# Will this change to a Trainium2 kernel pass its check?

The kernel runs 3 model parts in a row (whispd, granmoe, helium) on the 8 cores of one Trainium2 chip. It is written with Tile and Bass and kept as a source tree under src/, which a build step joins into one file. The check builds it, runs it in the instruction-level simulator with the race detector on, and compares the outputs with a reference. The source before the change passes.

## The change

~~~diff
--- a/src/common/stream.py
+++ b/src/common/stream.py
@@ -1,17 +1,21 @@
-RING = 8
+RING, TRICKLE = 8, 2
 class Load:
-    def __init__(self, name, dst, src, after=()):
-        self.name, self.dst, self.src, self.after = name, dst, src, after
+    def __init__(self, name, dst, src, after=(), trickle=False):
+        self.name, self.dst, self.src, self.after, self.trickle = name, dst, src, after, trickle
 def slot(k, i):
     return k.sem(f"stream.{i % RING}")
-def issue(k, loads, first):
-    for i, load in enumerate(loads, first):
+def complete(k, engine, i):
+    engine.wait_ge(slot(k, i), 16 * (i // RING + 1))
+def issue(k, loads):
+    for i, load in enumerate(loads):
         for name, count in load.after:
             k.sp.wait_ge(k.sem(name), count)
-        if i >= RING:
-            k.sp.wait_ge(slot(k, i), 16 * (i // RING))
+        ahead = i - (TRICKLE if load.trickle else RING)
+        if ahead >= 0:
+            complete(k, k.sp, ahead)
+        if load.trickle and i >= RING:
+            complete(k, k.sp, i - RING)
         k.sp.dma_start(out=load.dst, in_=load.src).then_inc(slot(k, i), 16)
 def need(k, engine, index, name):
-    i = index[name]
-    engine.wait_ge(slot(k, i), 16 * (i // RING + 1))
+    complete(k, engine, index[name])
 
--- a/src/granmoe/experts.py
+++ b/src/granmoe/experts.py
@@ -6,22 +6,24 @@
 from src.common.transpose import turn
 from src.granmoe import tokens
 from src.granmoe.config import EXPERTS
-BLOCK = (0, 0, 2, 2, 2, 2, 6, 6)
+from src.granmoe.loads import TRICKLE
+def block(e, matrix, slot):
+    return slot // 2 * 2 if (e, matrix) in TRICKLE else (0, 0, 2, 2, 2, 2, 6, 6)[slot]
 def products(k, e, slots, index):
     t, ring, order = k.t, e % 2, tokens.ORDER
-    begun = {BLOCK[slot] for slot in order[: order.index(slots[0])]}
+    seen = {(w, block(e, w, slot)) for w in ("wg", "wu") for slot in order[: order.index(slots[0])]}
     for slot in slots:
         if e == 0:
             tokens.ready(k, k.pe, slot)
         for w, bank, done, used in (("wg", 4, "moe.g", "moe.silu"), ("wu", 6, "moe.u", "moe.hid")):
             if slot == order[0] and e >= 2:
                 wait(k, k.pe, (used, e - 1))
-            if BLOCK[slot] not in begun:
-                need(k, k.pe, index, f"{w}{e}.{BLOCK[slot]}")
+            if (w, block(e, w, slot)) not in seen:
+                need(k, k.pe, index, f"{w}{e}.{block(e, w, slot)}")
+                seen.add((w, block(e, w, slot)))
             last = k.pe.matmul(k.ps[bank + ring][:, :], lhsT=t.h_m[:, slot, :], rhs=getattr(t, f"{w}{e}")[:, slot, :], start=slot == order[0], stop=slot == order[-1], skip_group_check=True)
             if slot == order[-1]:
                 last.then_inc(k.sem(done), 1)
-        begun.add(BLOCK[slot])
 def hidden(k, e):
     t, ring = k.t, e % 2
     wait(k, k.act, ("moe.g", e + 1), ("moe.hid", max(e - 1, 0)), ("moe.rs", 2))
--- a/src/granmoe/loads.py
+++ b/src/granmoe/loads.py
@@ -4,18 +4,18 @@
     gain = k.ins["granmoe_g_m"]
     rows = [(k.t.moe_gain_in[:, s : s + n], gain[f : f + 128 * n].rearrange("(p c) -> p c", c=n)) for s, f, n in BLOCKS]
     return rows + [(k.t.gates[:], k.ins["granmoe_gates"][:, :])]
-GATES = {
-    (2, "wu"): [("heads2", 32), ("heads2.left", 32)],
-    (3, "wu"): [("y0", 48)],
-}
+GATES = {(2, "wu"): [("heads2", 32), ("heads2.left", 32)]}
+TRICKLE = ((2, "wg"), (3, "wg"), (3, "wu"))
 def weights(k):
     out = []
     for e in range(EXPERTS):
         for short, name in (("wg", "gate"), ("wu", "up")):
-            src, dst = k.ins["granmoe_w_" + name], getattr(k.t, f"{short}{e}")
+            src, dst, trickle = k.ins["granmoe_w_" + name], getattr(k.t, f"{short}{e}"), (e, short) in TRICKLE
             for s, f, n in BLOCKS:
-                after = GATES.get((e, short), ()) if s == 0 else ()
-                out.append(Load(f"{short}{e}.{s}", dst[:, s : s + n, :], src[e, f : f + 128 * n, :].rearrange("(p c) n -> p c n", c=n), after))
-        out.append(Load(f"wd{e}", getattr(k.t, f"wd{e}")[:], k.ins["granmoe_w_down"][e].rearrange("(p c) n -> p c n", c=4), GATES.get((e, "wd"), ())))
-    return out
+                rows, step = src[e, f : f + 128 * n, :].rearrange("(p c) n -> p c n", c=n), 2 if trickle else n
+                for c in range(0, n, step):
+                    after = GATES.get((e, short), ()) if s + c == 0 else ()
+                    out.append(Load(f"{short}{e}.{s + c}", dst[:, s + c : s + c + step, :], rows[:, c : c + step, :], after, trickle))
+        out.append(Load(f"wd{e}", getattr(k.t, f"wd{e}")[:], k.ins["granmoe_w_down"][e].rearrange("(p c) n -> p c n", c=4)))
+    return out[:-1], out[-1:]
 
--- a/src/main.py
+++ b/src/main.py
@@ -15,11 +15,11 @@
     slab, banks = arena.slab(nc)
     with slab, banks as psum:
         k = Context(tc, ins, psum, shared.PLACES + whispd_plan.PLACES + granmoe_plan.PLACES + helium_plan.PLACES)
-        with tc.tile_critical(name="stack"):
+        with tc.tile_critical(name="stack", no_gpsimd_drain=True):
             schedule.emit(k)
         y0, y1, y2 = outs
-        nc.sync.dma_start(out=y0[0:128, :], in_=k.t.y0[:])
-        nc.sync.dma_start(out=y0[128:192, :], in_=k.t.y0_rest[:])
+        nc.sync.dma_start(out=y2[:, :], in_=k.t.y2[:].rearrange("b r c -> b (r c)"))
+        nc.scalar.dma_start(out=y0[0:128, :], in_=k.t.y0[:])
         nc.sync.dma_start(out=y1[:, :], in_=k.t.y1[:])
-        nc.sync.dma_start(out=y2[:, :], in_=k.t.y2[:].rearrange("b r c -> b (r c)"))
+        nc.scalar.dma_start(out=y0[128:192, :], in_=k.t.y0_rest[:])
 
--- a/src/schedule.py
+++ b/src/schedule.py
@@ -1,4 +1,5 @@
 from src.common import consts, exchange, stream, tables, vectors, warm
+from src.common.order import wait
 from src.granmoe import combine, experts
 from src.granmoe import loads as granmoe_loads
 from src.granmoe import tokens as granmoe_tokens
@@ -8,8 +9,8 @@
 from src.helium import tokens as helium_tokens
 from src.whispd import biases, cross_attn, cross_kv, cross_q, handover, loads, mlp, norms, out_proj, qkv, self_attn
 def emit(k):
-    experts_weights, (projections, rest) = granmoe_loads.weights(k), helium_loads.weights(k)
-    every = loads.weights(k) + experts_weights[:-1] + projections + experts_weights[-1:] + rest
+    (experts_weights, last_down), (projections, rest) = granmoe_loads.weights(k), helium_loads.weights(k)
+    every = loads.weights(k) + experts_weights + projections + last_down + rest
     index = {load.name: i for i, load in enumerate(every)}
     enter(k, every)
     whispd(k, index)
@@ -18,14 +19,12 @@
     settle(k)
 def enter(k, every):
     vectors.fetch(k, k.sp, "kv", loads.group(k, "kv"))
-    vectors.fetch(k, k.act, "qkv", loads.group(k, "qkv"))
-    vectors.fetch(k, k.act, "gain", loads.group(k, "gain"))
-    stream.issue(k, every, 0)
+    stream.issue(k, every)
     tables.logs(k)
     k.locate()
     consts.emit(k)
     exchange.meet(k)
-    for name in ("cross", "mlp"):
+    for name in ("gain", "qkv", "cross", "mlp"):
         vectors.fetch(k, k.pool, name, loads.group(k, name))
     vectors.fetch(k, k.pool, "granmoe", granmoe_loads.vectors(k))
     vectors.fetch(k, k.pool, "helium", helium_loads.vectors(k))
@@ -33,9 +32,10 @@
     t = k.t
     k.pe.wait_ge(k.sem("consts.pool"), 1)
     warm.spin(k, 40)
-    norms.enter(k, index)
-    biases.emit(k)
-    qkv.seed(k)
+    wait(k, k.pe, ("vec.kv", 32), ("consts.dve", 2))
+    norms.statistics(k, index)
+    biases.emit(k, 0)
+    norms.enter(k)
     cross_kv.turned(k, 0, index)
     cross_kv.lifted(k, 0)
     for i in range(cross_kv.OWN):
@@ -46,6 +46,10 @@
         cross_kv.copies(k, i)
         if i == 0:
             norms.turn_in(k)
+        if i == 2:
+            k.pe.wait_ge(k.sem("vec.qkv"), 48)
+            qkv.seed(k)
+            biases.emit(k, 1)
         if i in (3, 5):
             cross_kv.piece(k, i // 4)
     qkv.emit(k, index)
@@ -62,7 +66,7 @@
     norms.other_gains(k)
     cross_q.seed(k)
     warm.spin(k, 24)
-    out_proj.project(k, "heads", index, "wo", t.mix_all)
+    out_proj.project(k, "heads", index, "wo", 2, t.mix_all)
     norms.before_cross(k, meanwhile=lambda: warm.spin(k, 30))
     cross_q.emit(k, index)
     out_proj.seed_bias(k)
@@ -72,7 +76,7 @@
     mlp.seed(k)
     warm.spin(k, 30, bank=3)
     consts.emit_folds(k)
-    out_proj.project(k, "heads2", index, "wco", t.mix_all2)
+    out_proj.project(k, "heads2", index, "wco", 6, t.mix_all2)
     norms.before_mlp(k, meanwhile=lambda: warm.spin(k, 30, bank=3))
     tables.gelu(k)
     mlp.up(k, index)
--- a/src/whispd/biases.py
+++ b/src/whispd/biases.py
@@ -2,23 +2,17 @@
 from src.common.matmul import row
 from src.common.order import wait
 from src.whispd.config import B_CK, B_CV, B_K, B_V, E
-def emit(k):
-    t, ps, ones = k.t, k.ps, k.t.ones
-    wait(k, k.pe, ("vec.kv", 32), ("vec.qkv", 48), ("consts.dve", 2))
-    for n, first in enumerate((B_CK, B_K)):
-        for h in range(3):
-            at = E if h == 1 else 0
-            last = row(k.pe, ps[6][at : at + E, 3 * n + h : 3 * n + h + 1], t.rows[0:1, first + h * E : first + h * E + E], ones[0:1, 0:1], opens=n == 0 and h < 2)
-    last.then_inc(k.sem("bias.pe"), 1)
-    for n, first in enumerate((B_CV, B_V)):
-        last = row(k.pe, ps[5][:, 192 * n : 192 * n + 192], ones[0:1, 0:128], t.rows[0:1, first : first + 192], opens=n == 0)
-    last.then_inc(k.sem("bias.pe"), 1)
-    wait(k, k.dve, ("bias.pe", 1))
-    by_column = ps[6][:, 0:6].rearrange("p (n h) -> p n h", n=2)
-    k.dve.tensor_copy(out=t.k_bias[0:E, :, 0:3:2], in_=by_column[0:E, :, 0:3:2]).then_inc(k.sem("bias.dve"), 1)
-    k.dve.tensor_copy(out=t.k_bias[E : 2 * E, :, 1], in_=by_column[E : 2 * E, :, 1]).then_inc(k.sem("bias.dve"), 1)
-    wait(k, k.dve, ("bias.pe", 2))
-    k.dve.tensor_copy(out=t.v_bias[:], in_=ps[5][:, 0:384].rearrange("p (n c) -> p n c", n=2)).then_inc(k.sem("bias.dve"), 1)
+def emit(k, n):
+    t, bank, ones = k.t, k.ps[5 + n], k.t.ones
+    first_k, first_v = ((B_CK, B_CV), (B_K, B_V))[n]
+    for h in range(3):
+        at = E if h == 1 else 0
+        row(k.pe, bank[at : at + E, 192 + h : 193 + h], t.rows[0:1, first_k + h * E : first_k + h * E + E], ones[0:1, 0:1], opens=h < 2)
+    row(k.pe, bank[:, 0:192], ones[0:1, 0:128], t.rows[0:1, first_v : first_v + 192], opens=True).then_inc(k.sem("bias.pe"), 1)
+    wait(k, k.dve, ("bias.pe", n + 1))
+    k.dve.tensor_copy(out=t.k_bias[0:E, n, 0:3:2], in_=bank[0:E, 192:195:2]).then_inc(k.sem("bias.dve"), 1)
+    k.dve.tensor_copy(out=t.k_bias[E : 2 * E, n, 1:2], in_=bank[E : 2 * E, 193:194]).then_inc(k.sem("bias.dve"), 1)
+    k.dve.tensor_copy(out=t.v_bias[:, n, :], in_=bank[:, 0:192]).then_inc(k.sem("bias.dve"), 1)
 def keys_out(k, out, bank, n, width, sem):
     t, dve = k.t, k.dve
     both = bank[0:E, 0 : 2 * width].rearrange("e (h r) -> e h r", h=2)
--- a/src/whispd/loads.py
+++ b/src/whispd/loads.py
@@ -17,9 +17,9 @@
 }
 def group(k, name):
     return [vector(k, v) for v in GROUPS[name]]
-def _rows(k, dst, name, pieces=1, after=()):
+def _rows(k, dst, name, pieces=1, after=(), trickle=False):
     w, src, n = getattr(k.t, dst), k.ins["whispd_" + name].rearrange("(p c) n -> p c n", c=6), 6 // pieces
-    return [Load(f"{dst}.{i}", w[:, n * i : n * i + n, :], src[:, n * i : n * i + n, :], after if i == 0 else ()) for i in range(pieces)]
+    return [Load(f"{dst}.{i}", w[:, n * i : n * i + n, :], src[:, n * i : n * i + n, :], after if i == 0 else (), trickle) for i in range(pieces)]
 def weights(k):
     mem = k.ins["whispd_mem"].rearrange("(i p) d -> p i d", p=128)
     down = k.ins["whispd_w_down"].rearrange("(m p) n -> p m n", p=128)
@@ -36,8 +36,8 @@
         *_rows(k, "wv", "w_v"),
         *_rows(k, "wo", "w_o", 2),
         *_rows(k, "wcq", "w_cq"),
-        *_rows(k, "wco", "w_co", 2),
-        *_rows(k, "wup", "w_up", 2),
+        *_rows(k, "wco", "w_co", 6, trickle=True),
+        *_rows(k, "wup", "w_up", 6, trickle=True),
         *[Load(f"wdown.{i}", k.t.wdown[:, 3 * i : 3 * i + 3, :], down[:, 3 * i : 3 * i + 3, :], heads if i == 0 else ()) for i in range(2)],
     ]
 
--- a/src/whispd/mlp.py
+++ b/src/whispd/mlp.py
@@ -16,7 +16,7 @@
     return k.ps[4 + m // 3][:, m % 3 * 96 : m % 3 * 96 + 96]
 def up(k, index):
     t = k.t
-    for i in range(2):
+    for i in (4, 5):
         need(k, k.pe, index, f"wup.{i}")
     for m in range(6):
         for c in ORDER:
--- a/src/whispd/norms.py
+++ b/src/whispd/norms.py
@@ -5,12 +5,14 @@
 from src.whispd.out_proj import residual
 def _of(k, first):
     return k.t.gains[:, first : first + 6]
-def enter(k, index):
+def _tiles(k):
+    return [[(k.t.x[:, i, lo : lo + 384], lo, []) for lo in (0, 384)] for i in range(2)]
+def statistics(k, index):
+    need(k, k.dve, index, "x")
+    prenorm.statistics(k, "ln_a", _tiles(k))
+def enter(k):
     t = k.t
-    need(k, k.dve, index, "x")
-    tiles = [[(t.x[:, i, lo : lo + 384], lo, []) for lo in (0, 384)] for i in range(2)]
-    prenorm.statistics(k, "ln_a", tiles)
-    prenorm.normalize(k, "ln_a", tiles)
+    prenorm.normalize(k, "ln_a", _tiles(k))
     k.dve.wait_ge(k.sem("vec.gain"), 32)
     k.dve.tensor_copy(out=t.gains[:, 0:12], in_=t.gains_in[:, 0:12]).then_inc(k.sem("gains.dve"), 1)
     k.dve.wait_ge(k.sem("gains.dve"), 1)
--- a/src/whispd/out_proj.py
+++ b/src/whispd/out_proj.py
@@ -20,10 +20,10 @@
 def gather(k, name, src, out, after):
     wait(k, k.pool, after)
     exchange.within_half(k, name, lambda g, member: (out[32 * g : 32 * g + 32].rearrange("p j q -> p (j q)"), src[:]))
-def project(k, name, index, weights, mixed):
+def project(k, name, index, weights, pieces, mixed):
     w = getattr(k.t, weights)
-    for i in range(2):
-        need(k, k.pe, index, f"{weights}.{i}")
+    need(k, k.pe, index, f"{weights}.{pieces - 2}")
+    need(k, k.pe, index, f"{weights}.{pieces - 1}")
     exchange.landed(k, k.pe, name, 32)
     for bank, lo, hi in HALVES:
         chain(k.pe, k.ps[bank][0:ROWS, 0 : hi - lo], [(mixed[:, j, :], w[:, j, lo:hi]) for j in range(6)]).then_inc(k.sem(name + ".pe"), 1)
--- a/src/whispd/qkv.py
+++ b/src/whispd/qkv.py
@@ -31,7 +31,7 @@
     both = ps[4][0:E, 0:384].rearrange("e (h q) -> e h q", h=2)
     k.act.copy(out=t.queries[0:E, 0:3:2, :], in_=both[:, :, mine]).then_inc(act, 1)
     k.act.copy(out=t.queries[0:E, 1, :], in_=ps[4][E : 2 * E, mine]).then_inc(act, 1)
-    k.dve.wait_ge(k.sem("qkv.pe"), 2)
+    wait(k, k.dve, ("qkv.pe", 2), ("bias.dve", 6))
     biases.keys_out(k, t.keys[0:E], ps[2], 1, 192, dve)
     k.dve.wait_ge(k.sem("qkv.pe"), 3)
     by_head = lambda ap, j: ap.rearrange("r (j h e) -> r j h e", j=j, h=3)
~~~

## Review

The diff moves qkv.seed and the second half of biases.emit in src/schedule.py into the middle of the cross_kv loop and reorders the vector fetches. From that hunk: in what order do the bias work, qkv.seed and the cross_kv steps stand?

~~~text
$ cat -n src/schedule.py | sed -n '1,80p'
1	from src.common import consts, exchange, stream, tables, vectors, warm
2	from src.granmoe import combine, experts
3	from src.granmoe import loads as granmoe_loads
4	from src.granmoe import tokens as granmoe_tokens
5	from src.helium import attend, cache, fold, output
6	from src.helium import loads as helium_loads
7	from src.helium import qkv as helium_qkv
8	from src.helium import tokens as helium_tokens
9	from src.whispd import biases, cross_attn, cross_kv, cross_q, handover, loads, mlp, norms, out_proj, qkv, self_attn
10	def emit(k):
11	    experts_weights, (projections, rest) = granmoe_loads.weights(k), helium_loads.weights(k)
12	    every = loads.weights(k) + experts_weights[:-1] + projections + experts_weights[-1:] + rest
13	    index = {load.name: i for i, load in enumerate(every)}
14	    enter(k, every)
15	    whispd(k, index)
16	    granmoe(k, index)
17	    helium(k, index)
18	    settle(k)
19	def enter(k, every):
20	    vectors.fetch(k, k.sp, "kv", loads.group(k, "kv"))
21	    vectors.fetch(k, k.act, "qkv", loads.group(k, "qkv"))
22	    vectors.fetch(k, k.act, "gain", loads.group(k, "gain"))
23	    stream.issue(k, every, 0)
24	    tables.logs(k)
25	    k.locate()
26	    consts.emit(k)
27	    exchange.meet(k)
28	    for name in ("cross", "mlp"):
29	        vectors.fetch(k, k.pool, name, loads.group(k, name))
30	    vectors.fetch(k, k.pool, "granmoe", granmoe_loads.vectors(k))
31	    vectors.fetch(k, k.pool, "helium", helium_loads.vectors(k))
32	def whispd(k, index):
33	    t = k.t
34	    k.pe.wait_ge(k.sem("consts.pool"), 1)
35	    warm.spin(k, 40)
36	    norms.enter(k, index)
37	    biases.emit(k)
38	    qkv.seed(k)
39	    cross_kv.turned(k, 0, index)
40	    cross_kv.lifted(k, 0)
41	    for i in range(cross_kv.OWN):
42	        if i + 1 < cross_kv.OWN:
43	            cross_kv.turned(k, i + 1, index)
44	            cross_kv.lifted(k, i + 1)
45	        cross_kv.products(k, i, index)
46	        cross_kv.copies(k, i)
47	        if i == 0:
48	            norms.turn_in(k)
49	        if i in (3, 5):
50	            cross_kv.piece(k, i // 4)
51	    qkv.emit(k, index)
52	    self_attn.scores(k)
53	    warm.spin(k, 6)
54	    self_attn.maxima(k)
55	    self_attn.shift(k)
56	    warm.spin(k, 8)
57	    self_attn.mix(k)
58	    warm.spin(k, 8)
59	    self_attn.turned(k)
60	    out_proj.gather(k, "heads", t.mix_t, t.mix_all, ("self.dve", 5))
61	    out_proj.seed_x(k, index)
62	    norms.other_gains(k)
63	    cross_q.seed(k)
64	    warm.spin(k, 24)
65	    out_proj.project(k, "heads", index, "wo", t.mix_all)
66	    norms.before_cross(k, meanwhile=lambda: warm.spin(k, 30))
67	    cross_q.emit(k, index)
68	    out_proj.seed_bias(k)
69	    cross_attn.emit(k)
70	    cross_attn.finish(k)
71	    out_proj.gather(k, "heads2", t.mix_t2, t.mix_all2, ("cross.mix_t", 1))
72	    mlp.seed(k)
73	    warm.spin(k, 30, bank=3)
74	    consts.emit_folds(k)
75	    out_proj.project(k, "heads2", index, "wco", t.mix_all2)
76	    norms.before_mlp(k, meanwhile=lambda: warm.spin(k, 30, bank=3))
77	    tables.gelu(k)
78	    mlp.up(k, index)
79	    mlp.quarter(k)
80	    tables.logs(k)
~~~

It gave the order: biases.emit and qkv.seed stood before cross_kv.turned(k, 0), and the changed second half lands after products(2) and copies(2). Following cross_kv from that loop: which banks do turned, lifted, products and copies use, and with which waits?

~~~text
$ cat -n src/whispd/cross_kv.py | sed -n '1,70p'
1	from src.common import exchange
2	from src.common.kinds import ADD
3	from src.common.matmul import chain
4	from src.common.order import wait
5	from src.common.stream import need
6	from src.common.transpose import turn
7	from src.whispd import biases
8	from src.whispd.config import E, HEADS
9	from src.whispd.qkv import pair_and_third
10	OWN = 6
11	PIECES = ((0, 4), (4, 6))
12	def turned(k, i, index):
13	    t = k.t
14	    need(k, k.pe, index, f"mem.{(0, 1, 1, 3, 3, 3)[i]}")
15	    wait(k, k.pe, ("kv.mem_t", i))
16	    turn(k.pe, [(k.pb[7][:, c * 128 : c * 128 + 128], t.mem[:, i, c:768:6]) for c in range(6)], t.ident).then_inc(k.sem("kv.turned"), 1)
17	def lifted(k, i):
18	    t = k.t
19	    wait(k, k.act, ("kv.turned", i + 1), ("kv.pe", max(i - 1, 0)))
20	    k.act.copy(out=t.mem_t[:, i % 2], in_=k.pb[7][:, 0:768].rearrange("p (c r) -> p c r", c=6)).then_inc(k.sem("kv.mem_t"), 1)
21	def products(k, i, index):
22	    t, ps, mem_t = k.t, k.ps[5 + i % 2], k.t.mem_t[:, i % 2]
23	    if i == 0:
24	        need(k, k.pe, index, "wck.0")
25	        need(k, k.pe, index, "wcv.0")
26	        wait(k, k.pe, ("bias.dve", 3))
27	    wait(k, k.pe, ("kv.out", max(3 * i - 3, 0)), ("kv.mem_t", i + 1))
28	    for n, (out, cols) in enumerate(pair_and_third(ps, 128)):
29	        chain(k.pe, out, [(t.wck[:, c, cols], mem_t[:, c, :]) for c in range(6)], opens=n == 0)
30	    chain(k.pe, ps[:, 256:448], [(mem_t[:, c, :], t.wcv[:, c, :]) for c in range(6)]).then_inc(k.sem("kv.pe"), 1)
31	def copies(k, i):
32	    t, ps, out = k.t, k.ps[5 + i % 2], k.sem("kv.out")
33	    wait(k, k.dve, ("kv.pe", i + 1))
34	    biases.keys_out(k, t.keys_c[0:E, i], ps, 0, 128, out)
35	    by_head = lambda ap: ap.rearrange("r (h e) -> r h e", h=HEADS)
36	    k.dve.tensor_tensor(out=t.values_c[:, i, :, 0:E], in0=by_head(ps[:, 256:448]), in1=by_head(t.v_bias[:, 0, :]), op=ADD).then_inc(out, 1)
37	def piece(k, n):
38	    t, (lo, hi) = k.t, PIECES[n]
39	    wait(k, k.pool, ("kv.out", 3 * hi))
40	    flat = lambda ap: ap.rearrange("p i h e -> p (i h e)")
41	    exchange.across_halves(k, f"kv.in{n}", [
42	        (flat(t.keys_c[0:E, OWN + lo : OWN + hi]), flat(t.keys_c[0:E, lo:hi])),
43	        (flat(t.values_c[:, OWN + lo : OWN + hi]), flat(t.values_c[:, lo:hi])),
44	    ])
~~~

Products use bank 5 + i%2, products(3) waits kv.out 6 (copies(1)), and biases.emit(k, 1) lands on bank 6 between copies(2) and products(3). The diff hunk puts qkv.seed just before it: does seed or anything in qkv.py make PE wait for copies(1), or touch bank 6?

~~~text
$ cat -n src/whispd/qkv.py | sed -n '1,50p'
1	from src.common.kinds import ADD, ds
2	from src.common.matmul import chain, row
3	from src.common.order import wait
4	from src.common.stream import need
5	from src.whispd import biases
6	from src.whispd.config import B_Q, E, ROWS
7	def pair_and_third(bank, n):
8	    return ((bank[:, 0:n], slice(0, 2 * E)), (bank[0:E, n : 2 * n], slice(2 * E, 3 * E)))
9	def seed(k):
10	    wait(k, k.pe, ("vec.qkv", 48), ("consts.dve", 2))
11	    for i, (out, cols) in enumerate(pair_and_third(k.ps[4], 192)):
12	        row(k.pe, out, k.t.rows[0:1, B_Q + cols.start : B_Q + cols.stop], k.t.ones[0:1, 0:192], opens=i == 0)
13	def emit(k, index):
14	    t, ps, pe = k.t, k.ps, k.pe
15	    done = k.sem("qkv.pe")
16	    wait(k, pe, ("ln_a.lo", 3), ("ln_a.hi", 3))
17	    for bank, name in ((4, "wq"), (2, "wk")):
18	        need(k, pe, index, name + ".0")
19	        for i, (out, cols) in enumerate(pair_and_third(ps[bank], 192)):
20	            last = chain(pe, out, [(getattr(t, name)[:, c, cols], t.h_t[:, c, :]) for c in range(6)], opens=bank == 2 and i == 0)
21	        last.then_inc(done, 1)
22	    need(k, pe, index, "wv.0")
23	    for j in range(2):
24	        last = chain(pe, ps[3][0:ROWS, j * 192 : j * 192 + 192], [(t.h_t[:, c, j * 96 : j * 96 + 96], t.wv[:, c, :]) for c in range(6)], opens=j == 0)
25	    last.then_inc(done, 1)
26	    copies(k)
27	def copies(k):
28	    t, ps, act, dve = k.t, k.ps, k.sem("qkv.act"), k.sem("qkv.dve")
29	    k.act.wait_ge(k.sem("qkv.pe"), 1)
30	    mine = ds(k.at.act_rows, 96)
31	    both = ps[4][0:E, 0:384].rearrange("e (h q) -> e h q", h=2)
32	    k.act.copy(out=t.queries[0:E, 0:3:2, :], in_=both[:, :, mine]).then_inc(act, 1)
33	    k.act.copy(out=t.queries[0:E, 1, :], in_=ps[4][E : 2 * E, mine]).then_inc(act, 1)
34	    k.dve.wait_ge(k.sem("qkv.pe"), 2)
35	    biases.keys_out(k, t.keys[0:E], ps[2], 1, 192, dve)
36	    k.dve.wait_ge(k.sem("qkv.pe"), 3)
37	    by_head = lambda ap, j: ap.rearrange("r (j h e) -> r j h e", j=j, h=3)
38	    wide = by_head(t.v_bias[0:ROWS, 1, :], 1).broadcast_to([ROWS, 2, 3, E])
39	    k.dve.tensor_tensor(out=t.values[:, :, :, 0:E], in0=by_head(ps[3][0:ROWS, 0:384], 2), in1=wide, op=ADD).then_inc(dve, 1)
~~~

From the helper names in biases.py and cross_kv.py: where are row, wait, chain and turn defined, and what else touches kv.out, bias.dve or bias.pe?

~~~text
$ grep -rnE 'kv\.out|bias\.dve|bias\.pe|def row|def wait|def chain|def turn|no_gpsimd_drain|biases\.|k_bias|v_bias' src
src/schedule.py:37:    biases.emit(k)
src/common/transpose.py:1:def turn(pe, blocks, ident):
src/common/order.py:1:def wait(k, engine, *conditions):
src/common/matmul.py:1:def chain(pe, out, pairs, opens=False):
src/common/matmul.py:6:def row(pe, out, ones, bias, opens=False):
src/whispd/cross_attn.py:15:        wait(k, k.pe, ("cq.act", 2), ("kv.out", 18))
src/whispd/cross_attn.py:32:def row_copy(k, h):
src/whispd/cross_kv.py:12:def turned(k, i, index):
src/whispd/cross_kv.py:26:        wait(k, k.pe, ("bias.dve", 3))
src/whispd/cross_kv.py:27:    wait(k, k.pe, ("kv.out", max(3 * i - 3, 0)), ("kv.mem_t", i + 1))
src/whispd/cross_kv.py:32:    t, ps, out = k.t, k.ps[5 + i % 2], k.sem("kv.out")
src/whispd/cross_kv.py:34:    biases.keys_out(k, t.keys_c[0:E, i], ps, 0, 128, out)
src/whispd/cross_kv.py:36:    k.dve.tensor_tensor(out=t.values_c[:, i, :, 0:E], in0=by_head(ps[:, 256:448]), in1=by_head(t.v_bias[:, 0, :]), op=ADD).then_inc(out, 1)
src/whispd/cross_kv.py:39:    wait(k, k.pool, ("kv.out", 3 * hi))
src/whispd/biases.py:12:    last.then_inc(k.sem("bias.pe"), 1)
src/whispd/biases.py:15:    last.then_inc(k.sem("bias.pe"), 1)
src/whispd/biases.py:16:    wait(k, k.dve, ("bias.pe", 1))
src/whispd/biases.py:18:    k.dve.tensor_copy(out=t.k_bias[0:E, :, 0:3:2], in_=by_column[0:E, :, 0:3:2]).then_inc(k.sem("bias.dve"), 1)
src/whispd/biases.py:19:    k.dve.tensor_copy(out=t.k_bias[E : 2 * E, :, 1], in_=by_column[E : 2 * E, :, 1]).then_inc(k.sem("bias.dve"), 1)
src/whispd/biases.py:20:    wait(k, k.dve, ("bias.pe", 2))
src/whispd/biases.py:21:    k.dve.tensor_copy(out=t.v_bias[:], in_=ps[5][:, 0:384].rearrange("p (n c) -> p n c", n=2)).then_inc(k.sem("bias.dve"), 1)
src/whispd/biases.py:25:    wide = t.k_bias[0:E, n, 0:3:2].rearrange("e (h o) -> e h o", o=1).broadcast_to([E, 2, width])
src/whispd/biases.py:27:    dve.tensor_scalar(out=out[:, 1, :], in0=bank[E : 2 * E, 0:width], scalar1=t.k_bias[E : 2 * E, n, 1:2], scalar2=None, op0=ADD).then_inc(sem, 1)
src/whispd/plan.py:21:    ("k_bias", [128, 2, 3], F32),
src/whispd/plan.py:22:    ("v_bias", [128, 2, 192], BF16),
src/whispd/self_attn.py:58:def turned(k):
src/whispd/qkv.py:35:    biases.keys_out(k, t.keys[0:E], ps[2], 1, 192, dve)
src/whispd/qkv.py:38:    wide = by_head(t.v_bias[0:ROWS, 1, :], 1).broadcast_to([ROWS, 2, 3, E])
src/whispd/norms.py:18:def turn_in(k):
src/granmoe/tokens.py:14:def turned(k):
src/granmoe/experts.py:31:def turned(k, e):
src/helium/attend.py:26:def turned(k):
~~~

qkv.seed waits only vec.qkv 48 and consts.dve 2, and the grep shows no kv.out wait beside cross_kv.py and cross_attn.py. From the row definition it pointed to in src/common: do matmul.row or matmul.chain hide any further wait?

~~~text
$ grep -rnE . src/common/matmul.py
1:def chain(pe, out, pairs, opens=False):
2:    last = None
3:    for i, (lhs_t, rhs) in enumerate(pairs):
4:        last = pe.matmul(out, lhsT=lhs_t, rhs=rhs, start=opens and i == 0, stop=i == len(pairs) - 1, skip_group_check=True)
5:    return last
6:def row(pe, out, ones, bias, opens=False):
7:    return chain(pe, out, [(ones, bias)], opens)
8:def split(width, piece=512):
9:    return [(a, min(width, a + piece)) for a in range(0, width, piece)]
~~~

The earlier grep placed def wait at src/common/order.py line 1, called by products, seed and biases.emit. From that result: does wait emit just one wait_ge per condition on the given engine, with no bookkeeping that would add an order between bank 6 users?

~~~text
$ grep -rnE . src/common/order.py
1:def wait(k, engine, *conditions):
2:    for name, count in conditions:
3:        engine.wait_ge(k.sem(name), count)
~~~

The grep listed norms.turn_in at src/whispd/norms.py line 18, emitted after copies(0) and so between products(0) and the new bias block, and the diff splits norms.enter. What do turn_in and enter wait on and signal, and could either make PE follow copies(1)?

~~~text
$ cat -n src/whispd/norms.py | sed -n '1,60p'
1	from src.common import prenorm
2	from src.common.order import wait
3	from src.common.stream import need
4	from src.whispd import config as c
5	from src.whispd.out_proj import residual
6	def _of(k, first):
7	    return k.t.gains[:, first : first + 6]
8	def enter(k, index):
9	    t = k.t
10	    need(k, k.dve, index, "x")
11	    tiles = [[(t.x[:, i, lo : lo + 384], lo, []) for lo in (0, 384)] for i in range(2)]
12	    prenorm.statistics(k, "ln_a", tiles)
13	    prenorm.normalize(k, "ln_a", tiles)
14	    k.dve.wait_ge(k.sem("vec.gain"), 32)
15	    k.dve.tensor_copy(out=t.gains[:, 0:12], in_=t.gains_in[:, 0:12]).then_inc(k.sem("gains.dve"), 1)
16	    k.dve.wait_ge(k.sem("gains.dve"), 1)
17	    k.act.wait_ge(k.sem("gains.dve"), 1)
18	def turn_in(k):
19	    t = k.t
20	    ready = [[("ln_a.dve", 8 + 2 * i), ("consts.pool", 1)] for i in range(2)]
21	    prenorm.transposed(k, "ln_a", 2, _of(k, c.GAIN_A), _of(k, c.BIAS_A), 2, t.h_t, ready)
22	def other_gains(k):
23	    wait(k, k.dve, ("vec.cross", 64), ("vec.mlp", 80))
24	    k.dve.tensor_copy(out=k.t.gains[:, 12:36], in_=k.t.gains_in[:, 12:36]).then_inc(k.sem("gains.dve"), 1)
25	    k.dve.wait_ge(k.sem("gains.dve"), 2)
26	    k.act.wait_ge(k.sem("gains.dve"), 2)
27	def before_cross(k, meanwhile):
28	    prenorm.residual(k, "ln_c", residual(k, "heads"), _of(k, c.GAIN_C), _of(k, c.BIAS_C), 2, k.t.h_t[:, :, 0:96], meanwhile)
29	def before_mlp(k, meanwhile):
30	    prenorm.residual(k, "ln_m", residual(k, "heads2"), _of(k, c.GAIN_M), _of(k, c.BIAS_M), 2, k.t.h_t[:, :, 0:96], meanwhile)
~~~

The order.wait and matmul helpers add no hidden wait, and turn_in hands ready conditions on ln_a.dve and consts.pool to prenorm.transposed and stands ahead of copies(1), so nothing read so far makes PE wait for copies(1) before the new bias block. The changed biases.emit also opens 0:192 after writing 192:195: what do the documents say of start flags, zero regions, and races?

~~~text
$ grep -rnE 'pending.?zero|zero.?region|[Rr]ace.?detect|vector.?clock|happens.before' docs
(library or docs, not printed)
~~~

The diff also drops the y0 48 gate on wu3 in src/granmoe/loads.py and adds a gpsimd drain option. From those hunks: where are the y0, wco and wup tiles placed?

~~~text
$ grep -rnE '"(wu[0-3]|wg[0-3]|wd[0-3]|y0|y0_rest|wco|wup|mix_all2|x|mem)"' src
src/schedule.py:75:    out_proj.project(k, "heads2", index, "wco", t.mix_all2)
src/schedule.py:119:    exchange.left_by_some(k, "y0", 64, handover.READERS)
src/schedule.py:120:    exchange.left_by_some(k, "y0_rest", 8, handover.OTHERS)
src/schedule.py:121:    exchange.at_root(k, ("y0_rest", 24), ("y1", 64))
src/whispd/handover.py:30:    exchange.to_all(k, "y0", _cut(k, t.y0, 0, READ))
src/whispd/handover.py:31:    exchange.to_root(k, "y0_rest", _cut(k, t.y0_rest, READ, 192))
src/whispd/plan.py:8:    ("mem", [128, 6, 768], BF16),
src/whispd/plan.py:13:    ("wco", [128, 6, 768], BF16),
src/whispd/plan.py:14:    ("wup", [128, 6, 768], BF16),
src/whispd/plan.py:25:    ("x", [96, 2, 768], BF16),
src/whispd/plan.py:47:    ("mix_all2", [128, 6, 96], BF16),
src/whispd/plan.py:49:    ("y0", [128, 768], BF16),
src/whispd/plan.py:52:OVER_X, _ = lay("state", AT["x"], [("probs_c", [128, 3, 12, 96], BF16)])
src/whispd/plan.py:53:OVER_PROBS, _ = lay("state", AT["x"], [("quarter_x", [96, 768], F32)])
src/whispd/plan.py:61:OVER_MEM, _ = lay("state", AT["mem_t"] + 1536, [("y0_rest", [64, 768], BF16)])
src/whispd/out_proj.py:9:    need(k, k.pe, index, "x")
src/whispd/loads.py:29:        Load("x", k.t.x[:], k.ins["whispd_x"].rearrange("(p r) d -> r p d", p=2)),
src/whispd/loads.py:39:        *_rows(k, "wco", "w_co", 2),
src/whispd/loads.py:40:        *_rows(k, "wup", "w_up", 2),
src/whispd/norms.py:10:    need(k, k.dve, index, "x")
src/granmoe/tokens.py:16:    exchange.landed(k, k.pe, "y0", 48)
src/granmoe/tokens.py:46:    exchange.landed(k, k.pool, "y0", 48)
src/granmoe/loads.py:9:    (3, "wu"): [("y0", 48)],
~~~

The documents grep pointed to docs/trainium-docs/memories/02-psum.md lines 105-206: a start flag clears has_written bits and not data, and two engines need an order per bank and quadrant. The y0 48 gate stays undecided. From the granmoe_plan named in main.py: where are wu3, wg2 and wg3 laid?

~~~text
$ cat -n src/granmoe/plan.py | sed -n '1,60p'
1	from src.common.arena import lay
2	from src.common.kinds import BF16, F32
3	from src.whispd import plan as before
4	EXPERTS, _ = lay("experts", 0, [(f"{n}{e}", [128, 4, 1024] if n == "wd" else [128, 8, 512], BF16) for e in range(4) for n in ("wg", "wu", "wd")])
5	CONSTS, CONSTS_END = lay("consts", before.CONSTS_END, [
6	    ("moe_gain_in", [128, 8], BF16),
7	    ("moe_gain", [128, 8], F32),
8	    ("gates", [128, 4], BF16),
9	    ("gated", [128, 4], F32),
10	    ("moe_squares", [128, 2], F32),
11	    ("moe_sum", [128, 1], F32),
12	    ("moe_rstd", [128, 1], F32),
13	])
14	LOW, LOW_END = lay("state", 0, [
15	    ("h_m", [128, 8, 128], BF16),
16	    ("eighth", [128, 1024], BF16),
17	    ("silu", [128, 2, 512], F32),
18	    ("hidden", [128, 2, 512], BF16),
19	    ("scratch", [128, 768], BF16),
20	])
21	assert LOW_END <= before.AT["keys_c"]
22	HIGH, HIGH_END = lay("state", before.AT["keys_c"], [
23	    ("hidden_t", [128, 2, 4, 128], BF16),
24	    ("part_m", [128, 1024], BF16),
25	    ("y1_own", [16, 1024], BF16),
26	])
27	assert HIGH_END <= before.AT["keys_c"] + 7680
28	FAR, FAR_END = lay("state", before.AT["values_c"], [
29	    ("y1_in", [128, 1024], BF16),
30	    ("y1", [128, 1024], BF16),
31	    ("x2_own", [3, 1024], BF16),
32	])
33	assert FAR_END <= before.AT["mem_t"] + 1536
34	PLACES = EXPERTS + CONSTS + LOW + HIGH + FAR
~~~

From the documents grep: 02-psum.md line 206 says the race detector faults unordered accesses of two engines to one bank and quadrant. From the same file: what do lines 183 to 212 say of an unordered matmul into bank 6 against a DVE read, whatever the columns?

~~~text
$ cat -n docs/trainium-docs/memories/02-psum.md | sed -n '183,212p'
(library or docs, not printed)
~~~

The layout of whispd tiles in src/whispd/plan.py was named by the tile grep, with OVER_X and OVER_MEM laid over earlier tiles. From that result: in which arenas do the whispd tiles lie, y0 among them?

~~~text
$ cat -n src/whispd/plan.py | sed -n '1,66p'
1	from src.common import plan as shared
2	from src.common.arena import lay
3	from src.common.kinds import BF16, F32
4	STREAM, _ = lay("stream", 0, [
5	    ("wq", [128, 6, 192], BF16),
6	    ("wk", [128, 6, 192], BF16),
7	    ("wv", [128, 6, 192], BF16),
8	    ("mem", [128, 6, 768], BF16),
9	    ("wck", [128, 6, 192], BF16),
10	    ("wcv", [128, 6, 192], BF16),
11	    ("wo", [128, 6, 768], BF16),
12	    ("wcq", [128, 6, 192], BF16),
13	    ("wco", [128, 6, 768], BF16),
14	    ("wup", [128, 6, 768], BF16),
15	    ("wdown", [128, 6, 768], BF16),
16	])
17	CONSTS, CONSTS_END = lay("consts", shared.END, [
18	    ("rows", [1, 4224], BF16),
19	    ("gains_in", [128, 36], BF16),
20	    ("gains", [128, 36], F32),
21	    ("k_bias", [128, 2, 3], F32),
22	    ("v_bias", [128, 2, 192], BF16),
23	])
24	STATE, STATE_END = lay("state", 0, [
25	    ("x", [96, 2, 768], BF16),
26	    ("xn", [96, 2, 768], BF16),
27	    ("h_t", [128, 6, 192], BF16),
28	    ("ln_stats", [96, 2, 2, 6], F32),
29	    ("ln_mean", [96, 2, 2], F32),
30	    ("ln_rstd", [96, 2], F32),
31	    ("ln_shift", [96, 1], F32),
32	    ("neg", [96, 3], BF16),
33	    ("neg9", [96, 9], F32),
34	    ("inverse", [96, 3], F32),
35	    ("queries", [65, 3, 96], BF16),
36	    ("keys", [65, 3, 192], BF16),
37	    ("values", [96, 2, 3, 65], BF16),
38	    ("probs", [96, 2, 288], BF16),
39	    ("mixed", [96, 192], BF16),
40	    ("mix_t", [32, 576], BF16),
41	    ("mix_all", [128, 6, 96], BF16),
42	    ("queries_c", [65, 3, 96], BF16),
43	    ("keys_c", [65, 12, 3, 128], BF16),
44	    ("values_c", [128, 12, 3, 65], BF16),
45	    ("mem_t", [128, 2, 6, 128], BF16),
46	    ("mix_t2", [32, 576], BF16),
47	    ("mix_all2", [128, 6, 96], BF16),
48	    ("slices", [96, 768], BF16),
49	    ("y0", [128, 768], BF16),
50	])
51	AT = {name: at for name, _, _, _, at in STATE}
52	OVER_X, _ = lay("state", AT["x"], [("probs_c", [128, 3, 12, 96], BF16)])
53	OVER_PROBS, _ = lay("state", AT["x"], [("quarter_x", [96, 768], F32)])
54	OVER_KEYS, _ = lay("state", AT["keys_c"], [
55	    ("hid_t", [128, 6, 96], BF16),
56	    ("part", [96, 768], BF16),
57	])
58	OWN, OVER_END = lay("state", AT["keys_c"] + 7680, [("own", [24, 768], BF16)])
59	AT |= {name: at for name, _, _, _, at in OVER_KEYS}
60	assert OVER_END <= AT["values_c"]
61	OVER_MEM, _ = lay("state", AT["mem_t"] + 1536, [("y0_rest", [64, 768], BF16)])
62	PLACES = STREAM + CONSTS + STATE + OWN + OVER_MEM + OVER_X + OVER_PROBS + OVER_KEYS
~~~

The last lines put y0 in the state arena, and src/granmoe/plan.py put wu3 in the experts arena; they do not show which bytes the dropped y0 48 gate protected, so that stays open. On bank 6, no line read makes PE wait for copies(1) before the new biases.emit(k, 1), or for that call's DVE copies before products(3). Does the check on the changed kernel report an unordered PSUM access?

## Verdict

1. The change splits biases.emit: half 0 uses bank 5 before the loop, half 1 writes bank 6 in iteration 2, after products(2) and copies(2).
2. Before, biases.emit preceded the loop, and products(0) waited for bias.dve 3 (cross_kv.py:26), all three bias copies, before either bank was reused. That wait now covers half 0 alone.
3. Products and copies of i use bank 5 + i%2 (lines 22, 32), so copies(1) on DVE reads bank 6. PE reaches half 1 having waited for kv.out 3*2-3 = 3 (line 27), which is copies(0). turned(3) and products(2) wait for kv.mem_t 3; lifted reaches back to kv.pe, not kv.out. qkv.seed waits for vec.qkv and consts.dve; turn_in stands earlier; order.wait and matmul.row add nothing. PE may therefore write bank 6 while copies(1) reads it.
4. On the other side, products(3) opens bank 6 after kv.out 3*3-3 = 6, copies(1), but not bias.dve 6. The DVE bias copies follow copies(2), so PE may overwrite what they read. The new bias.dve 6 wait in qkv.copies is on DVE and does not help.
5. 02-psum.md makes unordered accesses of two engines to one bank and quadrant a detector fault. Its start flag clears bits, not data, so reopening 0:192 keeps 192:195.
6. Open: the dropped y0 gate on wu3, the gpsimd drain option, and the moved vector fetches on Pool. Bank 6 weighs most: data race.

Forecast: data race.

## The check

~~~text
tile_stack_whispd_granmoe_helium.py: 46 modules, 1502 lines
E   concourse.bass_interp.WorkerRaceCondition: Worker process crashed during simulation: 1 (exit code 1), 2 (exit code 1), 3 (exit code 1), 4 (exit code 1), 5 (exit code 1), 6 (exit code 1), 7 (exit code 1), 8 (exit code 1)
E   Worker 1 raised bass_rust.PsumBankConflict: PSUM bank conflict (core 0): PE WRITE(banks) and the earlier DVE READ(banks) both use PSUM bank 6, partitions 0-31, and nothing orders them: the earlier instruction is DVE instruction #33 and engine PE is only synchronized with DVE instructions through #27. Two engines may not access one 2048-byte PSUM bank within the same 32-partition quadrant at the same time, reads included and whether or not their bytes overlap (here partitions 0-127 on DVE and 0-63 on PE): the bank is one single-ported RAM per partition and the hardware does not arbitrate. On trn2 the NEFF runs to completion and NRT reports TRAINIUM_NC_ERROR_TYPE_PSUM_COLLISION (NRT_EXEC_COMPLETED_WITH_ERR, code 1004), a colliding read can return corrupted data and a colliding Activation or DVE write is mostly dropped; measured for every pairing of a PE write, an Activation read or write and a DVE read or write in one block, clean across quadrants and across banks. Order the two with a semaphore wait, or put them on different banks. (neuron-cc's scheduler fences such pairs, in a pa
E   Prior Instruction I-620 : DVE TensorTensor out=[dt.bfloat16@timed_kernel/values_c_139_set+195:[[2340, 128], [65, 3], [1, 64]]] in=[dt.float32@banks_set+3328:[[4096, 128], [1, 192]], dt.bfloat16@timed_kernel/v_bias_119_set:[[384, 128], [1, 192]]] op=AluOpType.add  update:S[kv.out]++1 layer=timed_kernel
E   Current Instruction I-661 :  PE Matmult out=[dt.float32@banks_set+3264:[[4096, 64], [1, 1]]] in=[dt.bfloat16@timed_kernel/ones_95_set:[[192, 1], [1, 1]], dt.bfloat16@timed_kernel/rows_115_set+192:[[4224, 1], [1, 64]]] start_tensor_calc=True stop_tensor_calc=True tile_size=(32, 64) tile_position=(0, 0)  layer=timed_kernel
E   Prior READ AP: PhysicalAccessPattern(ap=[[4096, 128], [1, 192]], offset=3328, dtype=dt.float32, dynamic_ap_info=None, memref='banks', memsetref='banks_set', shape_register=None, bass_ap=None)
E   Current WRITE AP: PhysicalAccessPattern(ap=[[4096, 64], [1, 1]], offset=3264, dtype=dt.float32, dynamic_ap_info=None, memref='banks', memsetref='banks_set', shape_register=None, bass_ap=None)
E   Prior Instruction Traceback:
E     File "test_sim_stack_whispd_granmoe_helium.py", line 1161, in test_tile_stack_whispd_granmoe_helium
E       _rtest()
E     File "test_sim_stack_whispd_granmoe_helium.py", line 867, in test_tile_stack_whispd_granmoe_helium
E       _ret = tile_stack_whispd_granmoe_helium_kernel(tc, ins, outs)
E     File "src/main.py:19, in tile_stack_whispd_granmoe_helium_kernel
E       schedule__emit(k)
E     File "src/schedule.py:16, in schedule__emit
E       schedule__whispd(k, index)
E     File "src/schedule.py:46, in schedule__whispd
E       whispd_cross_kv__copies(k, i)
E     File "src/whispd/cross_kv.py:36, in whispd_cross_kv__copies
E       k.dve.tensor_tensor(out=t.values_c[:, i, :, 0:whispd_config__E], in0=by_head(ps[:, 256:448]), in1=by_head(t.v_bias[:, 0, :]), op=common_kinds__ADD).then_inc(out, 1)
E   Current Instruction Traceback:
E     File "test_sim_stack_whispd_granmoe_helium.py", line 1161, in test_tile_stack_whispd_granmoe_helium
E       _rtest()
E     File "test_sim_stack_whispd_granmoe_helium.py", line 867, in test_tile_stack_whispd_granmoe_helium
E       _ret = tile_stack_whispd_granmoe_helium_kernel(tc, ins, outs)
E     File "src/main.py:19, in tile_stack_whispd_granmoe_helium_kernel
E       schedule__emit(k)
E     File "src/schedule.py:16, in schedule__emit
E       schedule__whispd(k, index)
E     File "src/schedule.py:52, in schedule__whispd
E       whispd_biases__emit(k, 1)
E     File "src/whispd/biases.py:10, in whispd_biases__emit
E       common_matmul__row(k.pe, bank[at : at + whispd_config__E, 192 + h : 193 + h], t.rows[0:1, first_k + h * whispd_config__E : first_k + h * whispd_config__E + whispd_config__E], ones[0:1, 0:1], opens=h < 2)
E     File "src/common/matmul.py:7, in common_matmul__row
E       return common_matmul__chain(pe, out, [(ones, bias)], opens)
E     File "src/common/matmul.py:4, in common_matmul__chain
E       last = pe.matmul(out, lhsT=lhs_t, rhs=rhs, start=opens and i == 0, stop=i == len(pairs) - 1, skip_group_check=True)
E   (The other workers' errors are in this exception's `raised`, and on stderr.)
1 failed
~~~

## Finding the cause

The check answered the question: bank 6, with biases.emit(k, 1) on PE against copies(1) on DVE, is unordered. The dropped y0 48 gate on wu3 remained open. From the lay calls in both plan files: where do the experts and stream arenas start in src/common/arena.py, and so do any whispd weights lie under wu3?

~~~text
$ cat -n src/common/arena.py | sed -n '1,60p'
1	import math
2	from types import SimpleNamespace
3	from concourse import mybir
4	from src.common.kinds import BF16, F32, width
5	FIRST, END = 16512, 229344
6	REGIONS = {}
7	_at = 0
8	for _name, _size in (("stream", 61440), ("experts", 98304), ("consts", 12800), ("state", 40288)):
9	    REGIONS[_name] = (_at, _size)
10	    _at += _size
11	assert FIRST + _at <= END, FIRST + _at
12	def lay(region, start, rows):
13	    out, at = [], start
14	    for name, shape, dtype in rows:
15	        size = math.prod(shape[1:]) * width(dtype)
16	        out.append((name, shape, dtype, region, at))
17	        at += -(-size // 32) * 32
18	    assert at <= REGIONS[region][1], (region, start, at)
19	    return out, at
20	def place(nc, placings):
21	    t = SimpleNamespace()
22	    for name, shape, dtype, region, at in placings:
23	        tensor = nc.alloc_sbuf_tensor_at(name, list(shape), dtype, offset=FIRST + REGIONS[region][0] + at)
24	        setattr(t, name, tensor)
25	    return t
26	def banks(psum):
27	    wide = psum[:, :].bitcast(BF16)
28	    f32 = [psum[:, 512 * b : 512 * (b + 1)] for b in range(8)]
29	    b16 = [wide[:, 1024 * b : 1024 * (b + 1)] for b in range(8)]
30	    return f32, b16
31	def slab(nc):
32	    return (
33	        nc.sbuf_tensor("slab", [128, END - FIRST], mybir.dt.uint8),
34	        nc.psum_tensor("banks", [128, 8 * 512], F32),
35	    )
~~~

The message names src/schedule.py line 52 as the emit of half 1, now in the changed source. From that line: what stands in the loop around it, and which PE waits stand ahead of it?

~~~text
$ cat -n src/schedule.py | sed -n '19,58p'
19	    settle(k)
20	def enter(k, every):
21	    vectors.fetch(k, k.sp, "kv", loads.group(k, "kv"))
22	    stream.issue(k, every)
23	    tables.logs(k)
24	    k.locate()
25	    consts.emit(k)
26	    exchange.meet(k)
27	    for name in ("gain", "qkv", "cross", "mlp"):
28	        vectors.fetch(k, k.pool, name, loads.group(k, name))
29	    vectors.fetch(k, k.pool, "granmoe", granmoe_loads.vectors(k))
30	    vectors.fetch(k, k.pool, "helium", helium_loads.vectors(k))
31	def whispd(k, index):
32	    t = k.t
33	    k.pe.wait_ge(k.sem("consts.pool"), 1)
34	    warm.spin(k, 40)
35	    wait(k, k.pe, ("vec.kv", 32), ("consts.dve", 2))
36	    norms.statistics(k, index)
37	    biases.emit(k, 0)
38	    norms.enter(k)
39	    cross_kv.turned(k, 0, index)
40	    cross_kv.lifted(k, 0)
41	    for i in range(cross_kv.OWN):
42	        if i + 1 < cross_kv.OWN:
43	            cross_kv.turned(k, i + 1, index)
44	            cross_kv.lifted(k, i + 1)
45	        cross_kv.products(k, i, index)
46	        cross_kv.copies(k, i)
47	        if i == 0:
48	            norms.turn_in(k)
49	        if i == 2:
50	            k.pe.wait_ge(k.sem("vec.qkv"), 48)
51	            qkv.seed(k)
52	            biases.emit(k, 1)
53	        if i in (3, 5):
54	            cross_kv.piece(k, i // 4)
55	    qkv.emit(k, index)
56	    self_attn.scores(k)
57	    warm.spin(k, 6)
58	    self_attn.maxima(k)
~~~

The arena lines answered the placement question: experts is a region of 98304 bytes after stream, apart from state where y0 lies, so wu3 and y0 share no bytes. The schedule lines add no wait for kv.out 6 on PE before biases.emit(k, 1). Does ordering both sides of bank 6 let the check pass?

PsumBankConflict on bank 6: the new biases.emit(k, 1) at src/schedule.py:52 makes PE write bank 6 (biases.py:10), while the last DVE read of copies(1) at src/whispd/cross_kv.py:36 may still be running. PE has waited only for kv.out 3 in products(2), 3*2-3, which covers copies(0); products(3) waits for kv.out 6, but stands after the bias block. The same bank is open on the other side: products(3) waits for kv.out 6, which precedes the three bias copies that DVE runs after copies(2), so it may overwrite bank 6 before bias.dve reaches 6. Before the change, both halves ran ahead of the loop, and bias.dve 3 in products(0) closed the other side.

~~~diff
--- a/src/schedule.py
+++ b/src/schedule.py
@@ -49,6 +49,7 @@
         if i == 2:
             k.pe.wait_ge(k.sem("vec.qkv"), 48)
             qkv.seed(k)
+            wait(k, k.pe, ("kv.out", 6))
             biases.emit(k, 1)
         if i in (3, 5):
             cross_kv.piece(k, i // 4)
--- a/src/whispd/cross_kv.py
+++ b/src/whispd/cross_kv.py
@@ -24,6 +24,8 @@
         need(k, k.pe, index, "wck.0")
         need(k, k.pe, index, "wcv.0")
         wait(k, k.pe, ("bias.dve", 3))
+    if i == 3:
+        wait(k, k.pe, ("bias.dve", 6))
     wait(k, k.pe, ("kv.out", max(3 * i - 3, 0)), ("kv.mem_t", i + 1))
     for n, (out, cols) in enumerate(pair_and_third(ps, 128)):
         chain(k.pe, out, [(t.wck[:, c, cols], mem_t[:, c, :]) for c in range(6)], opens=n == 0)
~~~

The bank 6 conflict should go away on both sides, no new cycle of waits should arise because DVE reaches copies(1) and the bias copies without needing products(3), and the check likely passes. The moved Pool fetches and the gpsimd drain option were not traced.

~~~text
tile_stack_whispd_granmoe_helium.py: 46 modules, 1505 lines
Relative error of output 0 in the simulator: 4.667e-03
Relative error of output 1 in the simulator: 5.049e-03
Relative error of output 2 in the simulator: 6.017e-03
1 passed
~~~

The fix was run again with one part left out at a time (lines of the changed kernel):
- src/schedule.py:52: needed; without it: E   concourse.bass_interp.WorkerRaceCondition: Worker process crashed during simulation: 1 (exit code 1), 2 (exit code 1), 3 (exit code 1), 4 (exit code 1), 5 (exit code 1), 6 (exit code 1), 7 (exit c
- src/whispd/cross_kv.py:27: needed; without it: E   concourse.bass_interp.WorkerRaceCondition: Worker process crashed during simulation: 1 (exit code 1), 2 (exit code 1), 3 (exit code 1), 4 (exit code 1), 5 (exit code 1), 6 (exit code 1), 7 (exit c

## Why

The change runs biases.emit(k, 1), which writes PSUM bank 6 on PE, after products(2) in src/schedule.py. Of kv.out, PE has by then waited for 3, which covers copies(0), while copies(1) on DVE reads bank 6 and ends at kv.out 6. The first run names this pair: PsumBankConflict, matmul I-661 against DVE I-620. On the other side, products(3) waited for kv.out 6 but not for the bias copies, which end at bias.dve 6. With PE waits for kv.out 6 before biases.emit(k, 1) and for bias.dve 6 in products(3), the check passed; with either left out it ended in WorkerRaceCondition. The cut-off messages of those two runs do not show the bank.

In the bias and cross_kv steps, the check passed where PE's waits before reusing bank 6 reached the count of DVE's last earlier read, and failed where one stopped short.

Read before the verdict: src/schedule.py:1-80, src/whispd/cross_kv.py:1-70, src/whispd/qkv.py:1-50, src/whispd/norms.py:1-60, src/granmoe/plan.py:1-60, docs/trainium-docs/memories/02-psum.md:183-212, src/whispd/plan.py:1-66.
